# Will this change to a Trainium2 kernel pass its check?

The kernel runs 3 model parts in a row (vith, stable3, phimoe) on the 8 cores of one Trainium2 chip. It is written with Tile and Bass and kept as a source tree under src/, which a build step joins into one file. The check builds it, runs it in the instruction-level simulator with the race detector on, and compares the outputs with a reference. The source before the change passes.

## The change

~~~diff
--- a/src/common/consts.py
+++ b/src/common/consts.py
@@ -1,4 +1,4 @@
-from src.common.types import AX, BF, EPS, F32, NEG, OP
+from src.common.types import AX, BF, EPS, F32, I32, NEG, ONE, OP
 COLS = {"g_a": (0, 10), "b_a": (10, 10), "g_m": (20, 10), "b_m": (30, 10), "b_up": (40, 5), "g_s": (45, 20), "b_s": (65, 20), "g_p": (85, 16), "b_p": (101, 16)}
 TENSORS = {
     "eye": (0, (128, 128), BF, 0, 8),
@@ -24,7 +24,9 @@
     pool.affine_select(t.eye[:], t.zero[:], pattern=[[-1, 128]], compare_op=OP.not_equal, fill=1.0, base=0, channel_multiplier=1).then_inc(s.cst, 1)
     pool.affine_select(t.low[:], t.zero[:], pattern=[[-1, 128]], compare_op=OP.is_ge, fill=NEG, base=0, channel_multiplier=1)
     pool.affine_select(t.lowT[:], t.zero[:], pattern=[[1, 128]], compare_op=OP.is_ge, fill=NEG, base=0, channel_multiplier=-1)
-    pool.memset(t.qk[:], 1.0).then_inc(s.cst, 1)
+    for heads, pair in ((slice(0, 2), 0), (slice(2, 4), ONE)):
+        pool.memset(t.qk[:, :, heads, 80:82].bitcast(I32), pair)
+    pool.memset(t.qk[:, :, :, 82:].bitcast(I32), 0).then_inc(s.cst, 1)
     pool.affine_select(t.upper[:], t.zero[:], pattern=[[-1, 128]], compare_op=OP.is_ge, fill=1.0, base=0, channel_multiplier=1)
     pool.memset(t.one_all[:], 1.0).then_inc(s.cst, 1)
     dve.memset(t.eps[:, 0:1], EPS)
@@ -33,6 +35,7 @@
     dve.memset(t.sel[:], 0.0)
     dve.memset(t.rows4[:], 0.0)
     dve.memset(t.bcol[:], 0.0)
+    dve.memset(t.bcol_a[:], 0.0)
     dve.memset(t.v[:, :, :, 80:81], 1.0).then_inc(s.cst_d, 1)
 def make_sel(k):
     t, s, dve = k.t, k.s, k.dve
--- a/src/common/sections.py
+++ b/src/common/sections.py
@@ -1,6 +1,6 @@
 TILES = {
     "first": (
-        "eye low lowT one_row sel cols colf eps st mv rcp upper one_all zero b_qkv row_qkv hT xn w_raw w_qkv xs qk v "
+        "eye low lowT one_row sel cols colf eps st mv rcp upper one_all zero b_qkv row_qkv bcol_a hT xn w_raw w_qkv xs qk v "
         "qkT P w_o w_up w_down own b_o b_down xo got mix mT h2 h2T x1 all2 hid0 hid1 part0 part1 part2 inbox y0 n1 nT row3 "
         "bcol rows4 angles raw3 w3 tmp3 alln hn w_o3 gates gates_f chosen chosen_b count route pick pick_g back gates_all "
         "chosen_all w_gate0 w_gate1 w_gate1b w_upm cs sn P3a0 P3a1 P3b0 P3b1 part3 qkT3 qk3 v3 mix3 inbox3 mT3 rot turn "
--- a/src/common/sems.py
+++ b/src/common/sems.py
@@ -3,7 +3,7 @@
     "d_full", "d_free",
     "mark",
     "cst", "cst_d",
-    "colf", "wsc", "wsq",
+    "colf", "wsc", "wsv",
     "n_st", "n_ag", "n_sd", "n_rs", "n_xn",
     "rv",
     "cb_a", "cb_d",
--- a/src/common/types.py
+++ b/src/common/types.py
@@ -1,6 +1,7 @@
 from concourse import mybir
 BF, F32 = mybir.dt.bfloat16, mybir.dt.float32
 FN, OP, AX = mybir.ActivationFunctionType, mybir.AluOpType, mybir.AxisListType
+I32, ONE = mybir.dt.int32, 0x3F80
 EPS, SCALE, NEG = 1e-6, 0.111803399, -(2.0**100)
 ALL = [list(range(8))]
 
--- a/src/common/warm.py
+++ b/src/common/warm.py
@@ -8,5 +8,6 @@
     for _ in range(count):
         k.pe.matmul(k.pd[d % 2][:, 0, :], k.t.eye[:], data, start=True, stop=True)
 def table(k, fn):
+    k.act.wait_ge(k.s.cst_d, 1)
     k.act.activation(k.t.mv[:, 0, 7:8], k.t.eps[:, 0:1], fn)
 
--- a/src/stable3/attend.py
+++ b/src/stable3/attend.py
@@ -36,5 +36,5 @@
     pe.wait_ge(s.d_free, max(d - 1, 0))
     pieces = [(sums[:, h, :], tile(weights_of(k, i, h // 2), h % 2, j), T.v3[:, j, h, :], j == 0, j == i) for h in range(HEADS) for j in range(i + 1)]
     multiply(k, pieces).then_inc(s.d_full, 1)
-    return weigh(k, d, 2 + i, sums, 4, T.mix3[:, i, :320].rearrange("p (h e) -> p h e", e=80))
+    return weigh(k, d, 4 + i, sums, 4, T.mix3[:, i, :320].rearrange("p (h e) -> p h e", e=80))
 
--- a/src/stable3/qkv.py
+++ b/src/stable3/qkv.py
@@ -1,10 +1,8 @@
-from concourse import mybir
 from src.common.exchange import GAIN
 from src.common.flip import blocks
 from src.common.stream import N
-from src.common.types import OP
+from src.common.types import I32, ONE, OP
 from src.stable3.config import HEADS, KT
-I32, ONE = mybir.dt.int32, 0x3F80
 def order_tokens(k, g):
     s, T = k.s, k.t
     k.pool.wait_ge((s.r_n1, s.r_n2)[g], GAIN)
--- a/src/vith/attend.py
+++ b/src/vith/attend.py
@@ -1,30 +1,36 @@
 from src.common.flip import blocks
 from src.common.softmax import exp_scores, lift, neg_max, weigh
 from src.common.types import AX
-def row_max(k, h, i, d, after_a):
+def queries(n):
+    return n // 2, n % 2, slice(n % 2 * 384, n % 2 * 384 + 384)
+def row_max(k, n, i, d, after_a):
     T, ps = k.t, k.pd[d % 2]
+    h, u, _ = queries(n)
+    i += 3 * u
     k.pe.wait_ge(k.s.a_free, after_a)
-    pieces = [(ps[:, u, :384], T.qkT[:80, h, i * 128 : i * 128 + 128], T.qkT[:80, 2 + h, u * 384 : u * 384 + 384], True, True) for u in range(2)]
+    pieces = [(ps[:, x, :384], T.qkT[:, h, i * 128 : i * 128 + 128], T.qkT[:, 2 + h, x * 384 : x * 384 + 384], True, True) for x in range(2)]
     return neg_max(k, d, pieces, ps[:, :, :384], T.qk[:, i, h, 80:81], AX.XY)
-def lift_half(k, h, u, d, after):
+def lift_part(k, n, d, after):
     T, out = k.t, blocks(k.pd[d % 2], 3, 128)
+    h, u, cols = queries(n)
     rows = [T.qk[:, 3 * u + i, h, :] for i in range(3)]
-    return lift(k, d, after, out, rows, out[:81].rearrange("p i n -> p (i n)"), T.qkT[:81, h, u * 384 : u * 384 + 384])
-def weights(k, h, j, a, after):
+    return lift(k, d, max(after, d - 1), out, rows, out.rearrange("p i n -> p (i n)"), T.qkT[:, h, cols])
+def weights(k, n, j, a, after):
     T, ps = k.t, k.pa[a % 2]
+    h, _, cols = queries(n)
     k.pe.wait_ge(k.s.d_free, after)
-    pieces = [(ps[:, u, :384], T.qkT[:81, 2 + h, j * 128 : j * 128 + 128], T.qkT[:81, h, u * 384 : u * 384 + 384], True, True) for u in range(2)]
-    return exp_scores(k, a, pieces, [(T.P[:, h, j].rearrange("p (u n) -> p u n", u=2), ps[:, :, :384])])
-def values(k, h, js, d, after_a):
+    pieces = [(ps[:, x, :384], T.qkT[:, 2 + h, j * 256 + x * 128 : j * 256 + x * 128 + 128], T.qkT[:, h, cols], True, True) for x in range(2)]
+    return exp_scores(k, a, pieces, [(T.P[:, h, 2 * j : 2 * j + 2, cols], ps[:, :, :384])])
+def values(k, n, d, after_a):
     s, T, pe = k.s, k.t, k.pe
-    sums = k.pd[d % 2][:, 0, :486].rearrange("p (i e) -> p i e", e=81)
+    h, u, _ = queries(n)
+    sums = k.pd[d % 2][:, 0, :243].rearrange("p (i e) -> p i e", e=81)
     pe.wait_ge(s.a_free, after_a)
     pe.wait_ge(s.d_free, max(d - 1, 0))
-    for j in js:
-        for i in range(6):
-            op = pe.matmul(sums[:, i, :], T.P[:, h, j, i * 128 : i * 128 + 128], T.v[:, j, h, :], start=j == 0 and i == 0, stop=j == 5, skip_group_check=True)
-    if js[-1] < 5:
-        return d
+    for j in range(6):
+        for i in range(3):
+            lo = (3 * u + i) * 128
+            op = pe.matmul(sums[:, i, :], T.P[:, h, j, lo : lo + 128], T.v[:, j, h, :], start=j == 0 and i == 0, stop=j == 5, skip_group_check=True)
     op.then_inc(s.d_full, 1)
-    return weigh(k, d, h, sums, 6, T.mix[:, :, h * 80 : h * 80 + 80])
+    return weigh(k, d, n, sums, 3, T.mix[:, 3 * u : 3 * u + 3, h * 80 : h * 80 + 80])
 
--- a/src/vith/load.py
+++ b/src/vith/load.py
@@ -12,18 +12,22 @@
         load(k, f"x{i}", t.xs[:, i], I["vith_x"][i * 128 : i * 128 + 128, :])
     def w(n):
         load(k, f"w_{n}", t.w_raw[:, "qkv".index(n)], I[f"vith_w_{n}"].rearrange("(p j) n -> p j n", p=128))
+    def b(n):
+        row(k, f"b_{n}", t.b_qkv[:, "qkv".index(n)], I[f"vith_b_{n}"])
     x(0)
     x(1)
     column(k, "g_a", I["vith_g_a"])
     column(k, "b_a", I["vith_b_a"])
-    for n in "kv":
-        w(n)
-    for n in "kv":
-        row(k, f"b_{n}", t.b_qkv[:, "qkv".index(n)], I[f"vith_b_{n}"])
-    for i in range(2, 6):
-        x(i)
-    row(k, "b_q", t.b_qkv[:, 0], I["vith_b_q"])
     w("q")
+    w("k")
+    b("q")
+    b("k")
+    x(2)
+    x(3)
+    w("v")
+    b("v")
+    x(4)
+    x(5)
 def second(k):
     t, I = k.t, k.ins
     k.pid = k.sp.partition_id()
--- a/src/vith/order.py
+++ b/src/vith/order.py
@@ -17,83 +17,70 @@
     stable3_load.early(k)
     load.third(k)
     consts.make(k)
-    warm.start(k, 80)
+    warm.start(k, 70)
+    warm.table(k, FN.Exp)
     consts.make_sel(k)
     for t in range(2):
         embed.stats(k, t)
-    for t in range(2):
-        embed.center(k, t, 0)
+    embed.center(k, 0, 0)
+    prep.bias_columns(k)
     prep.to_float(k, 0, 20, N["b_a"], 1)
-    prep.scale_weights(k, k.dve, "kv", range(6), k.s.wsc)
-    prep.scale_weights(k, k.act, "kv", range(6, 10), k.s.wsc)
+    prep.scale_weights(k, k.dve, "qk", range(6), k.s.wsc)
+    prep.scale_weights(k, k.act, "qk", range(6, 10), k.s.wsc)
     exchange.hello(k)
+    embed.center(k, 1, 0)
+    embed.stats(k, 2)
     a = d = 0
-    flipped, held = [], []
+    flipped, rows = [], []
     for t in range(TILES):
         a = embed.flip_tile(k, t, a)
         flipped.append(a)
-        if 0 < t < 5:
+        if t == 0:
+            a = bias = prep.bias_row(k, "qk", a)
+        if t + 3 < TILES:
+            embed.stats(k, t + 3)
+        if 0 < t < TILES - 1:
             embed.center(k, t + 1, flipped[t - 1])
-        if t == 4:
-            prep.scale_weights(k, k.dve, "q", range(10), k.s.wsq)
-        if t in (0, 4):
-            part = "q" if t else "kv"
-            d = prep.bias_row(k, part, d)
-            prep.bias_row_out(k, part, d - 1)
+        if t >= 2:
+            a = qkv.columns(k, t - 2, a, rows[t - 2])
         if t >= 1:
-            a = qkv.project(k, "kv", t - 1, a, flipped[t - 1])
-            held.append(a)
-        if t + 2 < 6:
-            embed.stats(k, t + 2)
-        if t >= 2:
-            a = qkv.columns(k, "kv", t - 2, a, held[t - 2])
+            a = qkv.project(k, "qk", t - 1, a, max(bias, flipped[t - 1]))
+            rows.append(a)
+        if t == 1:
+            prep.scale_weights(k, k.act, "v", range(10), k.s.wsv)
+        if t == 2:
+            a = prep.bias_row(k, "v", a)
+        if t >= 3:
+            a = qkv.project(k, "v", t - 3, a, a)
     out_proj.add_bias(k)
-    a = qkv.project(k, "kv", 5, a, flipped[5])
-    held.append(a)
-    a = qkv.columns(k, "kv", 4, a, held[4])
-    a = qkv.project(k, "q", 0, a, 0)
-    a = qkv.columns(k, "kv", 5, a, held[5])
+    a = qkv.columns(k, 4, a, rows[4])
+    a = qkv.project(k, "qk", 5, a, flipped[5])
+    a = qkv.project(k, "v", 3, a, 0)
+    a = qkv.columns(k, 5, a, a - 1)
     return a, d
-MAXIMA = {1: [(0, 0)], 2: [(0, 1)], 3: [(0, 2), (1, 0)], 4: [(0, 3), (1, 1)], 5: [(0, 4)]}
 def attention(k, a, d):
-    cols = []
-    for t in range(TILES):
-        rows = a if t else a - 1
-        if t < 5:
-            a = qkv.project(k, "q", t + 1, a, 0)
-        a = qkv.columns(k, "q", t, a, rows)
-        cols.append(a)
-        for h, i in MAXIMA.get(t, []):
-            d = attend.row_max(k, h, i, d, cols[t - 1])
-        if t == 4:
-            d = attend.lift_half(k, 0, 0, d, d - 1)
-    warm.table(k, FN.Exp)
-    d = attend.row_max(k, 0, 5, d, a)
-    d = attend.row_max(k, 1, 2, d, a)
-    first = d = attend.lift_half(k, 0, 1, d, d - 1)
-    d = attend.row_max(k, 1, 3, d, a)
-    prep.to_float(k, 20, 45, N["b_down"], 2)
-    weights.bias_columns(k)
-    prep.to_float(k, 45, 117, N["b_p"], 3)
-    for j in range(3):
-        a = attend.weights(k, 0, j, a, first)
-        if j < 2:
-            d = attend.row_max(k, 1, 4 + j, d, a - 1)
-    d = attend.lift_half(k, 1, 0, d, d - 1)
-    a = attend.weights(k, 0, 3, a, first)
-    second = d = attend.lift_half(k, 1, 1, d, d - 1)
-    for j in range(4, 6):
-        a = attend.weights(k, 0, j, a, first)
-    held = a
-    for j in range(6):
-        a = attend.weights(k, 1, j, a, second)
-        if j < 3:
-            d = attend.values(k, 0, (2 * j, 2 * j + 1), d, held)
-        elif j == 3:
-            d = attend.values(k, 1, (0, 1, 2), d, a - 1)
-        else:
-            d = attend.values(k, 1, (j - 1,), d, a - 1)
-    d = attend.values(k, 1, (5,), d, a)
+    cols, sums, held = a, None, None
+    for i in range(3):
+        d = attend.row_max(k, 0, i, d, cols)
+        if i < 2:
+            a = qkv.project(k, "v", 4 + i, a, 0)
+    for n in range(4):
+        scored = d
+        if n < 3:
+            d = attend.row_max(k, n + 1, 0, d, cols)
+        d = lifted = attend.lift_part(k, n, d, scored)
+        if n:
+            d = attend.values(k, n - 1, d, held)
+        for j in range(3):
+            a = attend.weights(k, n, j, a, lifted)
+            if n < 3 and j < 2:
+                d = attend.row_max(k, n + 1, j + 1, d, cols)
+        held = a
+        if n == 2:
+            prep.to_float(k, 20, 45, N["b_down"], 2)
+            weights.bias_columns(k)
+            prep.to_float(k, 45, 117, N["b_p"], 3)
+    d = attend.values(k, 3, d, held)
     return a, d
 def owner(k, a, d):
     out_proj.send_mix(k, d)
--- a/src/vith/out_proj.py
+++ b/src/vith/out_proj.py
@@ -8,7 +8,6 @@
     for n in ("b_o", *(f"own{i}" for i in range(6))):
         pool.wait_ge(s.ld[N[n] % 16], 16 * (N[n] // 16 + 1))
     pool.wait_ge(s.n_xn, 6)
-    pool.wait_ge(s.wsq, 1)
     pool.tensor_tensor(T.xo[:], T.own[:], T.b_o[:], OP.add).then_inc(s.xo, 1)
 def send_mix(k, after_d):
     k.pool.wait_ge(k.s.hello, GAIN)
--- a/src/vith/plan.py
+++ b/src/vith/plan.py
@@ -1,7 +1,8 @@
 from src.common.types import BF, F32
 TENSORS = {
     "b_qkv": (2848, (1, 3, 160), BF, 0, 0),
-    "row_qkv": (3808, (1, 3, 160), BF, 0, 0),
+    "row_qkv": (3808, (128, 3, 160), BF, 0, 0),
+    "bcol_a": (4768, (128, 10, 32), BF, 0, 0),
     "hT": (16384, (128, 10, 768), BF, 0, 0),
     "xn": (31744, (128, 2, 1280), BF, 0, 0),
     "w_raw": (44544, (128, 3, 10, 160), BF, 0, 0),
@@ -35,7 +36,7 @@
     "n1": (186496, (96, 1280), BF, 3, 5),
     "nT": (189056, (128, 2, 10, 32), BF, 3, 6),
 }
-FIRST = ["x0", "x1", "g_a", "b_a", "w_k", "w_v", "b_k", "b_v", "x2", "x3", "x4", "x5", "b_q", "w_q"]
+FIRST = ["x0", "x1", "g_a", "b_a", "w_q", "w_k", "b_q", "b_k", "x2", "x3", "w_v", "b_v", "x4", "x5"]
 SECOND = [f"own{t}" for t in range(6)] + ["g_m", "b_m", "b_up", "b_o", "b_down"]
 W_O = ["w_o0", "w_o1"]
 THIRD = ["w_up", "w_down"]
--- a/src/vith/prep.py
+++ b/src/vith/prep.py
@@ -1,7 +1,7 @@
 from src.common.consts import COLS, col
 from src.common.stream import N
 from src.common.types import FN, OP
-PARTS = {"q": slice(0, 1), "kv": slice(1, 3)}
+PARTS = {"qk": slice(0, 2), "v": slice(2, 3)}
 def to_float(k, lo, hi, last, count):
     for i in range(max(last - 15, 0), last + 1):
         k.dve.wait_ge(k.s.ld[i % 16], 16 * (i // 16 + 1))
@@ -17,21 +17,23 @@
         else:
             op = eng.tensor_scalar(out, raw, col(k, "g_a", j), None, OP.mult)
     op.then_inc(sem, 1)
-def bias_row(k, part, d):
-    s, t, pe = k.s, k.t, k.pe
-    out = k.pd[d % 2][:1, 0, : 160 * len(part)]
-    for n in ("b_a", *(f"w_{n}" for n in part)):
-        pe.wait_ge(s.ld[N[n] % 16], 16 * (N[n] // 16 + 1))
-    pe.wait_ge(s.d_free, max(d - 1, 0))
+def bias_columns(k):
+    lo, n = COLS["b_a"][0], N["b_a"]
+    k.dve.wait_ge(k.s.ld[n % 16], 16 * (n // 16 + 1))
+    k.dve.tensor_copy(k.t.bcol_a[:, :, 0], k.t.cols[:, lo : lo + 10])
+def bias_row(k, part, a):
+    s, t, pe, act, slot = k.s, k.t, k.pe, k.act, k.pa[a % 2]
+    n = 160 * len(part)
+    for x in (*(f"w_{x}" for x in part), *(f"b_{x}" for x in part)):
+        pe.wait_ge(s.ld[N[x] % 16], 16 * (N[x] // 16 + 1))
+    pe.wait_ge(s.colf, 1)
+    pe.wait_ge(s.a_free, max(a - 1, 0))
     for j in range(10):
-        op = pe.matmul(out, t.cols[:, COLS["b_a"][0] + j : COLS["b_a"][0] + j + 1], t.w_raw[:, PARTS[part], j], start=j == 0, stop=j == 9)
-    op.then_inc(s.d_full, 1)
-    return d + 1
-def bias_row_out(k, part, d):
-    s, dve = k.s, k.dve
-    for n in part:
-        dve.wait_ge(s.ld[N[f"b_{n}"] % 16], 16 * (N[f"b_{n}"] // 16 + 1))
-    dve.wait_ge(s.d_full, d + 1)
-    out, b = (x[:, PARTS[part]].rearrange("p s n -> p (s n)") for x in (k.t.row_qkv, k.t.b_qkv))
-    dve.tensor_tensor(out, k.pd[d % 2][:1, 0, : 160 * len(part)], b, OP.add).then_inc(s.d_free, 1)
+        rows = slice(32 * (j % 4), 32 * (j % 4) + 32)
+        pe.matmul(slot[rows, 0, :n], t.bcol_a[:, j, :], t.w_raw[:, PARTS[part], j], start=j < 4, stop=j > 5 and j != 8)
+    b = t.b_qkv[:, PARTS[part]].rearrange("p s n -> p (s n)")
+    pe.matmul(slot[:32, 0, :n], t.eye[:1, :32], b, start=False, stop=True).then_inc(s.a_full, 1)
+    act.wait_ge(s.a_full, a + 1)
+    act.copy(t.row_qkv[:, PARTS[part]].rearrange("p s n -> p (s n)"), slot[:, 0, :n]).then_inc(s.a_free, 1)
+    return a + 1
 
--- a/src/vith/qkv.py
+++ b/src/vith/qkv.py
@@ -5,29 +5,23 @@
     s, T, pe, act = k.s, k.t, k.pe, k.act
     out = k.pa[a % 2][:, 0, : 160 * len(part)]
     pe.wait_ge(s.a_free, max(a - 1, after_a))
-    pe.wait_ge(s.wsc if part == "kv" else s.wsq, 2 if part == "kv" else 1)
+    pe.wait_ge(s.wsc if part == "qk" else s.wsv, 2 if part == "qk" else 1)
     for j in range(KT):
         pe.matmul(out, T.hT[:, j, t * 128 : t * 128 + 128], T.w_qkv[:, PARTS[part], j], start=j == 0, stop=False)
-    pe.wait_ge(s.d_free, 1 if part == "kv" else 2)
-    pe.matmul(out, T.one_row[:], T.row_qkv[:, PARTS[part]].rearrange("p s n -> p (s n)"), start=False, stop=True).then_inc(s.a_full, 1)
+    pe.matmul(out, T.rows4[:], T.row_qkv[:, PARTS[part]].rearrange("p s n -> p (s n)"), start=False, stop=True).then_inc(s.a_full, 1)
     act.wait_ge(s.cst, 3)
     act.wait_ge(s.a_full, a + 1)
     heads = out.rearrange("p (h e) -> p h e", e=80)
-    if part == "kv":
-        act.copy(T.qk[:, t, 2:, :80], heads[:, :2])
-        act.copy(T.v[:, t, :, :80], heads[:, 2:]).then_inc(s.a_free, 1)
-    else:
-        act.copy(T.qk[:, t, :2, :80], heads).then_inc(s.a_free, 1)
+    act.copy(T.qk[:, t, :, :80] if part == "qk" else T.v[:, t, :, :80], heads).then_inc(s.a_free, 1)
     return a + 1
-def columns(k, part, t, a, after_a):
+def columns(k, t, a, after_a):
     s, T = k.s, k.t
-    h0 = 2 if part == "kv" else 0
-    out = blocks(k.pa[a % 2], 2, 128)
+    out = blocks(k.pa[a % 2], 4, 128)
     k.pe.wait_ge(s.a_free, max(a - 1, after_a))
-    for i in range(2):
-        op = k.pe.transpose(out[:, i, :], T.qk[:, t, h0 + i, :], T.eye[:])
+    for i in range(4):
+        op = k.pe.transpose(out[:, i, :], T.qk[:, t, i, :], T.eye[:])
     op.then_inc(s.a_full, 1)
     k.act.wait_ge(s.a_full, a + 1)
-    k.act.copy(T.qkT[:81, h0 : h0 + 2, t * 128 : t * 128 + 128], out[:81]).then_inc(s.a_free, 1)
+    k.act.copy(T.qkT[:, :, t * 128 : t * 128 + 128], out).then_inc(s.a_free, 1)
     return a + 1
 
~~~

## Review

The change rewrites the vith attention phase, its semaphores and the constants. This read asks where rows4, sel, eye, cols and colf lie and what make and make_sel write to them on which engine.

~~~text
$ cat -n src/common/consts.py | sed -n '1,48p'
1	from src.common.types import AX, BF, EPS, F32, NEG, OP
2	COLS = {"g_a": (0, 10), "b_a": (10, 10), "g_m": (20, 10), "b_m": (30, 10), "b_up": (40, 5), "g_s": (45, 20), "b_s": (65, 20), "g_p": (85, 16), "b_p": (101, 16)}
3	TENSORS = {
4	    "eye": (0, (128, 128), BF, 0, 8),
5	    "low": (256, (128, 128), BF, 0, 8),
6	    "lowT": (512, (128, 128), BF, 0, 8),
7	    "one_row": (768, (1, 128), BF, 0, 8),
8	    "rows4": (13760, (128, 128), BF, 0, 8),
9	    "sel": (1024, (128, 2, 32), BF, 0, 8),
10	    "cols": (1152, (128, 117), BF, 0, 8),
11	    "colf": (1408, (128, 117), F32, 0, 8),
12	    "eps": (1888, (128, 2), F32, 0, 8),
13	    "st": (1920, (128, 3, 4, 6), F32, 0, 8),
14	    "mv": (2208, (128, 3, 8), F32, 0, 8),
15	    "rcp": (2304, (128, 2, 8), F32, 0, 8),
16	    "upper": (7840, (128, 128), BF, 0, 8),
17	    "one_all": (8096, (128, 128), BF, 0, 8),
18	    "zero": (8384, (128, 128), F32, 0, 0),
19	}
20	def make(k):
21	    t, s, dve, pool = k.t, k.s, k.dve, k.pool
22	    pool.memset(t.zero[:], 0.0).then_inc(s.cst, 1)
23	    pool.wait_ge(s.cst, 1)
24	    pool.affine_select(t.eye[:], t.zero[:], pattern=[[-1, 128]], compare_op=OP.not_equal, fill=1.0, base=0, channel_multiplier=1).then_inc(s.cst, 1)
25	    pool.affine_select(t.low[:], t.zero[:], pattern=[[-1, 128]], compare_op=OP.is_ge, fill=NEG, base=0, channel_multiplier=1)
26	    pool.affine_select(t.lowT[:], t.zero[:], pattern=[[1, 128]], compare_op=OP.is_ge, fill=NEG, base=0, channel_multiplier=-1)
27	    pool.memset(t.qk[:], 1.0).then_inc(s.cst, 1)
28	    pool.affine_select(t.upper[:], t.zero[:], pattern=[[-1, 128]], compare_op=OP.is_ge, fill=1.0, base=0, channel_multiplier=1)
29	    pool.memset(t.one_all[:], 1.0).then_inc(s.cst, 1)
30	    dve.memset(t.eps[:, 0:1], EPS)
31	    dve.memset(t.eps[:, 1:2], -0.5)
32	    dve.memset(t.one_row[:], 1.0)
33	    dve.memset(t.sel[:], 0.0)
34	    dve.memset(t.rows4[:], 0.0)
35	    dve.memset(t.bcol[:], 0.0)
36	    dve.memset(t.v[:, :, :, 80:81], 1.0).then_inc(s.cst_d, 1)
37	def make_sel(k):
38	    t, s, dve = k.t, k.s, k.dve
39	    dve.wait_ge(s.cst, 2)
40	    dve.wait_ge(s.cst_d, 1)
41	    for c in range(4):
42	        dve.memset(t.rows4[32 * c : 32 * c + 1, :], 1.0)
43	    with k.nc.allow_low_precision("sums of 0 and 1"):
44	        for i in range(2):
45	            op = dve.tensor_reduce(t.sel[:, i, i * 16 : i * 16 + 16], t.eye[:].rearrange("p (r q) -> p q r", q=16), AX.X, OP.add)
46	    op.then_inc(s.cst_d, 1)
47	def col(k, name, j, rows=slice(0, 128)):
48	    return k.t.colf[rows, COLS[name][0] + j : COLS[name][0] + j + 1]
~~~

This read asks at which offsets and for which sections the vith tensors lie.

~~~text
$ cat -n src/vith/plan.py | sed -n '1,41p'
1	from src.common.types import BF, F32
2	TENSORS = {
3	    "b_qkv": (2848, (1, 3, 160), BF, 0, 0),
4	    "row_qkv": (3808, (1, 3, 160), BF, 0, 0),
5	    "hT": (16384, (128, 10, 768), BF, 0, 0),
6	    "xn": (31744, (128, 2, 1280), BF, 0, 0),
7	    "w_raw": (44544, (128, 3, 10, 160), BF, 0, 0),
8	    "w_qkv": (54144, (128, 3, 10, 160), BF, 0, 0),
9	    "xs": (190336, (128, 6, 1280), BF, 0, 0),
10	    "qk": (36864, (128, 6, 4, 128), BF, 0, 1),
11	    "v": (63744, (128, 6, 2, 81), BF, 0, 1),
12	    "qkT": (65696, (128, 4, 768), BF, 0, 1),
13	    "P": (16384, (128, 2, 6, 768), BF, 1, 1),
14	    "w_o": (75776, (128, 10, 1280), BF, 0, 2),
15	    "w_up": (139776, (128, 10, 640), BF, 0, 4),
16	    "w_down": (152576, (128, 5, 1280), BF, 0, 5),
17	    "own": (165376, (96, 1280), BF, 0, 2),
18	    "b_o": (205696, (96, 1280), BF, 0, 2),
19	    "b_down": (208256, (96, 1280), BF, 0, 3),
20	    "xo": (190336, (96, 1280), F32, 1, 2),
21	    "got": (167936, (96, 8, 160), BF, 1, 2),
22	    "mix": (170496, (128, 6, 160), BF, 1, 2),
23	    "mT": (172416, (128, 10, 96), BF, 2, 2),
24	    "h2": (174336, (96, 1280), BF, 2, 2),
25	    "h2T": (176896, (128, 3, 10, 2, 16), BF, 2, 4),
26	    "x1": (178816, (96, 1280), F32, 2, 6),
27	    "all2": (16384, (128, 3, 8, 10, 2, 16), BF, 2, 4),
28	    "hid0": (50944, (128, 5, 256), BF, 3, 5),
29	    "hid1": (53504, (128, 5, 256), BF, 3, 4),
30	    "part0": (56064, (128, 1280), BF, 3, 4),
31	    "part1": (58624, (128, 1280), BF, 3, 6),
32	    "part2": (61184, (128, 1280), BF, 3, 6),
33	    "inbox": (64256, (128, 2, 2, 1280), BF, 3, 6),
34	    "y0": (183936, (96, 1280), BF, 3, 8),
35	    "n1": (186496, (96, 1280), BF, 3, 5),
36	    "nT": (189056, (128, 2, 10, 32), BF, 3, 6),
37	}
38	FIRST = ["x0", "x1", "g_a", "b_a", "w_k", "w_v", "b_k", "b_v", "x2", "x3", "x4", "x5", "b_q", "w_q"]
39	SECOND = [f"own{t}" for t in range(6)] + ["g_m", "b_m", "b_up", "b_o", "b_down"]
40	W_O = ["w_o0", "w_o1"]
41	THIRD = ["w_up", "w_down"]
~~~

This read asks which waits and increments lift, neg_max, exp_scores and weigh carry.

~~~text
$ cat -n src/common/softmax.py | sed -n '1,38p'
1	from src.common.types import FN, OP, SCALE
2	def multiply(k, pieces):
3	    for out, lhsT, rhs, start, stop in pieces:
4	        op = k.pe.matmul(out, lhsT, rhs, start=start, stop=stop)
5	    return op
6	def neg_max(k, d, pieces, scores, out, axis):
7	    s = k.s
8	    k.pe.wait_ge(s.d_free, max(d - 1, 0))
9	    multiply(k, pieces).then_inc(s.d_full, 1)
10	    k.dve.wait_ge(s.d_full, d + 1)
11	    k.dve.tensor_reduce(out, scores, axis, OP.max, negate=True).then_inc(s.d_free, 1)
12	    return d + 1
13	def lift(k, d, after, blocks, sources, moved, out):
14	    s = k.s
15	    k.pe.wait_ge(s.d_free, after)
16	    for i, src in enumerate(sources):
17	        op = k.pe.transpose(blocks[:, i, :], src, k.t.eye[:])
18	    op.then_inc(s.d_full, 1)
19	    k.dve.wait_ge(s.d_full, d + 1)
20	    k.dve.tensor_copy(out, moved).then_inc(s.d_free, 1)
21	    return d + 1
22	def exp_scores(k, a, pieces, moves):
23	    s = k.s
24	    k.pe.wait_ge(s.a_free, max(a - 1, 0))
25	    multiply(k, pieces).then_inc(s.a_full, 1)
26	    k.act.wait_ge(s.a_full, a + 1)
27	    for out, scores in moves:
28	        op = k.act.activation(out, scores, FN.Exp, scale=SCALE)
29	    op.then_inc(s.a_free, 1)
30	    return a + 1
31	def weigh(k, d, n, sums, count, out):
32	    s, dve = k.s, k.dve
33	    r = k.t.rcp[:, n % 2, :count]
34	    dve.wait_ge(s.d_full, d + 1)
35	    dve.reciprocal(r, sums[:, :, 80]).then_inc(s.rv, 1)
36	    dve.wait_ge(s.rv, n + 1)
37	    dve.tensor_tensor(out, sums[:, :, :80], r.unsqueeze(2).to_broadcast([128, count, 80]), OP.mult).then_inc(s.d_free, 1)
38	    return d + 1
~~~

The three reads showed the offsets and the waits. The memsets of rows4 carry no increment of their own; the later DVE memset of v in make and the last tensor_reduce in make_sel signal cst_d. row_qkv ends at 4768, so bcol_a would take 4768 to 5408. Hazards named so far: a neighbour on that range, rows4 or bcol_a read by PE unordered, the count of a_free, the old wsq wait of pool, the count n of rv. What do the flips, statistics and centring wait for and increment?

~~~text
$ cat -n src/vith/embed.py | sed -n '1,24p'
1	from src.common import norm
2	from src.common.flip import blocks, flip
3	from src.common.stream import N
4	ROWS = slice(0, 128)
5	def stats(k, t):
6	    n = N[f"x{t}"]
7	    k.dve.wait_ge(k.s.ld[n % 16], 16 * (n // 16 + 1))
8	    norm.root(k, t, ROWS, norm.part(k, t, k.t.xs[:, t], ROWS, 1280, range(4)))
9	def center(k, t, after_a):
10	    k.dve.wait_ge(k.s.a_full, after_a)
11	    norm.center(k, t, k.t.xs[:, t], ROWS, k.t.xn[:, t % 2])
12	def flip_tile(k, t, a):
13	    s, pe, act = k.s, k.pe, k.act
14	    pe.wait_ge(s.n_xn, t + 1)
15	    pe.wait_ge(s.a_free, max(a - 1, 0))
16	    slot = k.pa[a % 2]
17	    for u in range(2):
18	        op = flip(k, blocks(slot[:, u : u + 1], 5, 128), k.t.xn[:, t % 2], ROWS, range(5 * u, 5 * u + 5), 10)
19	    op.then_inc(s.a_full, 1)
20	    act.wait_ge(s.a_full, a + 1)
21	    for u in range(2):
22	        op = act.copy(k.t.hT[:, 5 * u : 5 * u + 5, t * 128 : t * 128 + 128], blocks(slot[:, u : u + 1], 5, 128))
23	    op.then_inc(s.a_free, 1)
24	    return a + 1
~~~

The plan of vith placed xo over the first part of xs, and add_bias waits for n_xn and, before the change, wsq. This read asks what add_bias and send_mix order and which tiles they touch.

~~~text
$ cat -n src/vith/out_proj.py | sed -n '1,47p'
1	from src.common.exchange import GAIN, push
2	from src.common.flip import blocks, flip
3	from src.common.stream import N
4	from src.common.types import OP
5	ROWS = slice(0, 96)
6	def add_bias(k):
7	    s, T, pool = k.s, k.t, k.pool
8	    for n in ("b_o", *(f"own{i}" for i in range(6))):
9	        pool.wait_ge(s.ld[N[n] % 16], 16 * (N[n] // 16 + 1))
10	    pool.wait_ge(s.n_xn, 6)
11	    pool.wait_ge(s.wsq, 1)
12	    pool.tensor_tensor(T.xo[:], T.own[:], T.b_o[:], OP.add).then_inc(s.xo, 1)
13	def send_mix(k, after_d):
14	    k.pool.wait_ge(k.s.hello, GAIN)
15	    k.pool.wait_ge(k.s.d_free, after_d)
16	    push(k, k.t.got[:], k.t.mix[:], k.s.r_mix, k.s.t_mix, rearrange="R (S p) t c -> S (t p) R c")
17	def flip_mix(k, a, d):
18	    s, T, pe = k.s, k.t, k.pe
19	    src = T.got[:].rearrange("p r c -> p (r c)")
20	    pe.wait_ge(s.r_mix, GAIN)
21	    halves = blocks(k.pa[a % 2], 5, 96), blocks(k.pd[d % 2], 5, 96)
22	    pe.wait_ge(s.a_free, max(a - 1, 0))
23	    flip(k, halves[0], src, ROWS, range(5), 10).then_inc(s.a_full, 1)
24	    pe.wait_ge(s.d_free, max(d - 1, 0))
25	    flip(k, halves[1], src, ROWS, range(5, 10), 10).then_inc(s.d_full, 1)
26	    k.act.wait_ge(s.a_full, a + 1)
27	    k.act.copy(T.mT[:, :5], halves[0]).then_inc(s.a_free, 1)
28	    k.dve.wait_ge(s.d_full, d + 1)
29	    k.dve.tensor_copy(T.mT[:, 5:], halves[1]).then_inc(s.d_free, 1)
30	    return a + 1, d + 1
31	def project(k, c, d, after_a, after_d):
32	    s, T, pe = k.s, k.t, k.pe
33	    ps, cols = k.pd[d % 2], slice(c * 640, c * 640 + 640)
34	    pe.wait_ge(s.a_free, after_a)
35	    pe.wait_ge(s.d_free, max(d - 1, after_d))
36	    for n in ("w_o0", "w_o1"):
37	        pe.wait_ge(s.ld[N[n] % 16], 16 * (N[n] // 16 + 1))
38	    for u in range(2):
39	        lo = c * 640 + u * 320
40	        for j in range(10):
41	            op = pe.matmul(ps[ROWS, u, :320], T.mT[:, j, :], T.w_o[:, j, lo : lo + 320], start=j == 0, stop=j == 9)
42	    op.then_inc(s.d_full, 1)
43	    k.dve.wait_ge(s.xo, 1)
44	    k.dve.wait_ge(s.d_full, d + 1)
45	    x1, xo = (x[:, cols].rearrange("p (u n) -> p u n", u=2) for x in (T.x1, T.xo))
46	    k.dve.tensor_tensor(x1, ps[ROWS, :, :320], xo, OP.add).then_inc(s.d_free, 1)
47	    return d + 1
~~~

The constants gave each tile an offset and two section numbers without their meaning. This read asks how the arena places tiles and handles the section numbers.

~~~text
$ cat -n src/common/arena.py | sed -n '1,26p'
1	from concourse import mybir
2	from src.common.consts import TENSORS as CONSTS
3	from src.phimoe.plan import TENSORS as PHIMOE
4	from src.stable3.plan import TENSORS as STABLE3
5	from src.vith.plan import TENSORS as VITH
6	BASE, END = 16640, 229344
7	TABLE = {**CONSTS, **VITH, **STABLE3, **PHIMOE}
8	def size(shape, dtype):
9	    n = mybir.dt.size(dtype)
10	    for d in shape[1:]:
11	        n *= d
12	    return n
13	def check_plan():
14	    rows = [(o, o + size(sh, dt), a, b, n) for n, (o, sh, dt, a, b) in TABLE.items()]
15	    for i, (lo, hi, a, b, n) in enumerate(rows):
16	        assert lo % 32 == 0 and BASE + hi <= END, (n, lo, hi)
17	        for lo2, hi2, a2, b2, m in rows[:i]:
18	            assert hi <= lo2 or hi2 <= lo or b < a2 or b2 < a, f"{n} {lo}-{hi} phases {a}-{b} and {m} {lo2}-{hi2} phases {a2}-{b2}"
19	def place(k):
20	    check_plan()
21	    nc = k.nc
22	    k.close.enter_context(nc.sbuf_tensor("arena", [128, END - BASE], mybir.dt.uint8))
23	    k.t = type("Tensors", (), {})()
24	    for name, (offset, shape, dtype, _, _) in TABLE.items():
25	        setattr(k.t, name, nc.alloc_sbuf_tensor_at(name, list(shape), dtype, offset=BASE + offset))
26	    k.pa, k.pd = ([nc.alloc_psum_tensor(f"{r}{i}", [128, 2, 512], mybir.dt.float32) for i in range(2)] for r in ("pa", "pd"))
~~~

The plan of vith showed its tensors but not those of the other models that may lie between 4768 and 5408 or over other moved accesses. This grep asks for the placement of tensors, with shape, in the plan of stable3.

~~~text
$ grep -rnE '": \([0-9]+, \(' src/stable3/plan.py
3:    "row3": (9856, (128, 2, 480), BF, 2, 7),
4:    "bcol": (11776, (128, 20, 32), BF, 0, 2),
5:    "cs": (15616, (128, 4, 20), BF, 0, 7),
6:    "sn": (15776, (128, 4, 20), BF, 0, 7),
7:    "angles": (15936, (128, 2, 4, 10), BF, 0, 7),
8:    "raw3": (101376, (128, 3, 2, 10, 320), BF, 0, 3),
9:    "w3": (31744, (128, 10, 3, 320), BF, 2, 7),
10:    "tmp3": (195456, (128, 2, 960), F32, 2, 3),
11:    "alln": (190336, (128, 2, 8, 10, 32), BF, 4, 6),
12:    "hn": (200576, (128, 10, 512), BF, 4, 7),
13:    "w_o3": (16384, (128, 3, 2560), BF, 5, 7),
14:    "P3a0": (53504, (128, 2, 384), BF, 5, 7),
15:    "P3a1": (55040, (128, 2, 384), BF, 5, 7),
16:    "P3b0": (56576, (128, 2, 512), BF, 5, 7),
17:    "P3b1": (186496, (128, 2, 512), BF, 6, 7),
18:    "qkT3": (133120, (128, 8, 512), BF, 5, 7),
19:    "qk3": (141312, (128, 4, 8, 128), BF, 5, 7),
20:    "v3": (149504, (128, 4, 4, 81), BF, 5, 7),
21:    "part3": (152576, (128, 2, 2560), BF, 6, 7),
22:    "y1": (178816, (96, 2560), BF, 7, 9),
23:    "y1b": (20480, (96, 2560), BF, 8, 9),
24:    "mix3": (4768, (128, 4, 384), BF, 4, 7),
25:    "inbox3": (165376, (128, 2, 2560), BF, 5, 9),
26:    "mT3": (175616, (128, 2, 3, 128), BF, 5, 7),
27:    "rot": (210816, (128, 2, 8, 20), F32, 5, 7),
28:    "turn": (2848, (128, 2, 8, 20), F32, 5, 7),
~~~

The tensors of phimoe have not been shown yet. This read asks where they lie, above all any at 4768 to 5408 and any over w_raw, w_qkv, hT and xs.

~~~text
$ cat -n src/phimoe/plan.py | sed -n '1,44p'
1	from concourse import mybir
2	from src.common.types import BF, F32
3	from src.phimoe.config import PIECES
4	TENSORS = {
5	    "gates": (8352, (128, 2, 2), BF, 0, 8),
6	    "gates_all": (8896, (128, 2, 16), BF, 0, 8),
7	    "chosen_all": (8960, (128, 2, 16), BF, 4, 8),
8	    "gates_f": (11808, (128, 4), F32, 4, 8),
9	    "chosen": (11840, (128, 4), F32, 4, 8),
10	    "chosen_b": (11872, (128, 4), BF, 4, 8),
11	    "count": (11904, (128, 1), mybir.dt.int32, 4, 8),
12	    "route": (11936, (128, 72), F32, 4, 8),
13	    "pick": (12224, (128, 2, 128), BF, 4, 8),
14	    "pick_g": (12736, (128, 2, 128), BF, 4, 8),
15	    "back": (13248, (128, 256), BF, 4, 8),
16	    "w_gate0": (75776, (128, 16, 448), BF, 3, 8),
17	    "w_gate1": (90112, (128, 12, 448), BF, 3, 8),
18	    "w_gate1b": (100864, (128, 4, 448), BF, 4, 8),
19	    "w_upm": (104448, (128, 2, 16, 448), BF, 4, 8),
20	    "w_dn_b": (62720, (128, 3, 2048), BF, 7, 8),
21	    "w_dn_a": (31744, (128, 4, 2048), BF, 8, 8),
22	    "h": (58624, (64, 2048), BF, 7, 7),
23	    "hall": (190336, (128, 2, 2048), BF, 7, 8),
24	    "hid_rows": (4768, (128, 512), BF, 8, 8),
25	    "sg": (48128, (128, 448), F32, 8, 8),
26	    "hid4": (29696, (128, 4, 128), BF, 8, 8),
27	    "hxT": (25600, (128, 16, 128), BF, 8, 8),
28	    "yx": (53504, (128, 2048), BF, 8, 9),
29	    "backs0": (50944, (128, 8, 128), BF, 6, 9),
30	    "backs1": (162816, (128, 8, 128), BF, 6, 9),
31	    "inbox4": (200576, (128, 8, 256), BF, 8, 9),
32	    "res": (198528, (128, 2, 256), BF, 7, 9),
33	    "y2": (199552, (128, 2, 256), BF, 8, 9),
34	    "part4": (133120, (128, 2, 2048), BF, 8, 9),
35	    "yx2": (141312, (128, 2048), BF, 8, 9),
36	    "extra": (145408, (128, 2048), BF, 8, 9),
37	    "back2": (149504, (128, 256), BF, 8, 9),
38	}
39	EARLY = ["g_p", "b_p", "gates", "gates_all"]
40	FIRST = [f"gate0{i}" for i in range(PIECES)] + [f"gate1{i}" for i in range(PIECES - 2)]
41	MIDDLE = [f"gate1{i}" for i in range(PIECES - 2, PIECES)] + [f"up{x}{i}" for i in range(2) for x in range(2)]
42	MIDDLE_B = [f"up{x}{i}" for i in range(2, PIECES) for x in range(2)]
43	LATE_B = [f"dn1{j}" for j in range(3)]
44	LATE_A = [f"dn0{j}{h}" for j in range(3) for h in range(2)] + ["dn03", "dn13"]
~~~

No tensor in the plans shares 4768 to 5408 in phase 0; mix3 begins in phase 4 and hid_rows in phase 8. New hazard: stats runs three tiles ahead while st and mv hold three slots. Which slot do part, root and center use, and do n_st, n_ag, n_sd or n_rs order them?

~~~text
$ cat -n src/common/norm.py | sed -n '1,21p'
1	from src.common.types import EPS, OP
2	def part(k, n, x, rows, width, quarters):
3	    w = width // 4
4	    for i in quarters:
5	        op = k.dve.bn_stats(k.t.st[rows, n % 3, i, :], x[:, i * w : (i + 1) * w])
6	    return op
7	def root(k, n, rows, last):
8	    s, dve = k.s, k.dve
9	    st, mv = k.t.st[rows, n % 3], k.t.mv[rows, n % 3]
10	    last.then_inc(s.n_st, 1)
11	    dve.wait_ge(s.n_st, n + 1)
12	    dve.bn_aggr(mv[:, 0:2], st[:]).then_inc(s.n_ag, 1)
13	    k.pool.wait_ge(s.n_ag, n + 1)
14	    mv = k.t.mv[:, n % 3]
15	    k.pool.tensor_tensor(mv[:, 3:4], mv[:, 1:2], k.t.eps[:, 0:1], OP.add).then_inc(s.n_sd, 1)
16	    k.pool.wait_ge(s.n_sd, n + 1)
17	    k.pool.tensor_tensor(mv[:, 2:3], mv[:, 3:4], k.t.eps[:, 1:2], OP.pow).then_inc(s.n_rs, 1)
18	def center(k, n, x, rows, out):
19	    mv = k.t.mv[rows, n % 3]
20	    k.dve.wait_ge(k.s.n_rs, n + 1)
21	    k.dve.tensor_scalar(out, x, mv[:, 0:1], mv[:, 2:3], OP.subtract, OP.mult).then_inc(k.s.n_xn, 1)
~~~

root and center use slot n%3 of st and mv, center(t) stands before stats(t+3) on DVE, and the n_rs wait of center with the n_st and n_ag waits of root covers the earlier reads of the slot, so that hazard closes. The diff showed part of scale_weights and to_float. This read asks which waits and increments both hold, on which engine the scaling runs, and who signals colf.

~~~text
$ cat -n src/vith/prep.py | sed -n '1,36p'
1	from src.common.consts import COLS, col
2	from src.common.stream import N
3	from src.common.types import FN, OP
4	PARTS = {"q": slice(0, 1), "kv": slice(1, 3)}
5	def to_float(k, lo, hi, last, count):
6	    for i in range(max(last - 15, 0), last + 1):
7	        k.dve.wait_ge(k.s.ld[i % 16], 16 * (i // 16 + 1))
8	    k.dve.tensor_copy(k.t.colf[:, lo:hi], k.t.cols[:, lo:hi]).then_inc(k.s.colf, 1)
9	def scale_weights(k, eng, part, js, sem):
10	    for n in part:
11	        eng.wait_ge(k.s.ld[N[f"w_{n}"] % 16], 16 * (N[f"w_{n}"] // 16 + 1))
12	    eng.wait_ge(k.s.colf, 1)
13	    for j in js:
14	        out, raw = (x[:, PARTS[part], j] for x in (k.t.w_qkv, k.t.w_raw))
15	        if eng is k.act:
16	            op = eng.activation(out, raw, FN.Copy, scale=col(k, "g_a", j))
17	        else:
18	            op = eng.tensor_scalar(out, raw, col(k, "g_a", j), None, OP.mult)
19	    op.then_inc(sem, 1)
20	def bias_row(k, part, d):
21	    s, t, pe = k.s, k.t, k.pe
22	    out = k.pd[d % 2][:1, 0, : 160 * len(part)]
23	    for n in ("b_a", *(f"w_{n}" for n in part)):
24	        pe.wait_ge(s.ld[N[n] % 16], 16 * (N[n] // 16 + 1))
25	    pe.wait_ge(s.d_free, max(d - 1, 0))
26	    for j in range(10):
27	        op = pe.matmul(out, t.cols[:, COLS["b_a"][0] + j : COLS["b_a"][0] + j + 1], t.w_raw[:, PARTS[part], j], start=j == 0, stop=j == 9)
28	    op.then_inc(s.d_full, 1)
29	    return d + 1
30	def bias_row_out(k, part, d):
31	    s, dve = k.s, k.dve
32	    for n in part:
33	        dve.wait_ge(s.ld[N[f"b_{n}"] % 16], 16 * (N[f"b_{n}"] // 16 + 1))
34	    dve.wait_ge(s.d_full, d + 1)
35	    out, b = (x[:, PARTS[part]].rearrange("p s n -> p (s n)") for x in (k.t.row_qkv, k.t.b_qkv))
36	    dve.tensor_tensor(out, k.pd[d % 2][:1, 0, : 160 * len(part)], b, OP.add).then_inc(s.d_free, 1)
~~~

weights.bias_columns stands in src/stable3/weights.py. This read asks what it writes and when raw3 and w3 are touched.

~~~text
$ cat -n src/stable3/weights.py | sed -n '1,35p'
1	from src.common.consts import COLS, col
2	from src.common.stream import N
3	from src.common.types import FN, OP
4	def combine(k, j):
5	    s, T, act, dve = k.s, k.t, k.act, k.dve
6	    if j == 0:
7	        act.wait_ge(s.colf, 3)
8	        for n in ("q0", "k0", "v0"):
9	            act.wait_ge(s.ld[N[n] % 16], 16 * (N[n] // 16 + 1))
10	        for n in ("q1", "k1", "v1"):
11	            dve.wait_ge(s.ld[N[n] % 16], 16 * (N[n] // 16 + 1))
12	    act.wait_ge(s.cb_d, max(j - 1, 0))
13	    tmp = T.tmp3[:, j % 2].rearrange("p (s c) -> p s c", s=3)
14	    act.activation(tmp, T.raw3[:, :, 0, j, :], FN.Copy, scale=col(k, "g_s", j)).then_inc(s.cb_a, 1)
15	    dve.wait_ge(s.cb_a, j + 1)
16	    dve.scalar_tensor_tensor(T.w3[:, j], T.raw3[:, :, 1, j, :], col(k, "g_s", 10 + j), tmp, OP.mult, OP.add).then_inc(s.cb_d, 1)
17	def bias_columns(k):
18	    n = N["b_s"]
19	    k.dve.wait_ge(k.s.ld[n % 16], 16 * (n // 16 + 1))
20	    lo = COLS["b_s"][0]
21	    k.dve.tensor_copy(k.t.bcol[:, :, 0], k.t.cols[:, lo : lo + 20])
22	def bias(k, a):
23	    s, T, pe, act, slot = k.s, k.t, k.pe, k.act, k.pa[a % 2]
24	    pe.wait_ge(s.colf, 3)
25	    for n in ("q0", "q1", "k0", "k1", "v0", "v1"):
26	        pe.wait_ge(s.ld[N[n] % 16], 16 * (N[n] // 16 + 1))
27	    pe.wait_ge(s.a_free, max(a - 1, 0))
28	    for b in range(2):
29	        for n in range(20):
30	            rows = slice(32 * (n % 4), 32 * (n % 4) + 32)
31	            op = pe.matmul(slot[rows, b, :480], T.bcol[:, n, :], T.raw3[:, :, n // 10, n % 10, b * 160 : b * 160 + 160], start=n < 4, stop=n >= 16)
32	    op.then_inc(s.a_full, 1)
33	    act.wait_ge(s.a_full, a + 1)
34	    act.copy(T.row3[:], slot[:, :, :480]).then_inc(s.a_free, 1)
35	    return a + 1
~~~

The memsets of qk in the change write words of 32 bits over bfloat16 pairs. How does the stable3 file write and then read the same layout of columns 80 to 127?

~~~text
$ cat -n src/stable3/qkv.py | sed -n '1,77p'
1	from concourse import mybir
2	from src.common.exchange import GAIN
3	from src.common.flip import blocks
4	from src.common.stream import N
5	from src.common.types import OP
6	from src.stable3.config import HEADS, KT
7	I32, ONE = mybir.dt.int32, 0x3F80
8	def order_tokens(k, g):
9	    s, T = k.s, k.t
10	    k.pool.wait_ge((s.r_n1, s.r_n2)[g], GAIN)
11	    for t in range(2 * g, 2 * g + 2):
12	        src = T.alln[:, g, :, :, t % 2 * 16 : t % 2 * 16 + 16].rearrange("p r j q -> p j r q")
13	        k.pool.tensor_copy(T.hn[:, :, t * 128 : t * 128 + 128].rearrange("p j (r q) -> p j r q", r=8), src).then_inc(s.hn, 1)
14	def prepare(k, after_a):
15	    T, pool = k.t, k.pool
16	    pool.memset(T.mix3[:, :, 320:], 0.0)
17	    for n in ("cos", "sin"):
18	        pool.wait_ge(k.s.ld[N[n] % 16], 16 * (N[n] // 16 + 1))
19	    for h in range(2):
20	        half = slice(h * 10, h * 10 + 10)
21	        pool.tensor_copy(T.cs[:, :, half], T.angles[:, 0])
22	        pool.tensor_scalar(T.sn[:, :, half], T.angles[:, 1], 2.0 * h - 1.0, None, OP.mult)
23	    pool.wait_ge(k.s.a_full, after_a)
24	    pool.memset(T.v3[:, :, :, 80:81], 1.0)
25	    pool.memset(T.qk3[:, :, :HEADS, 80:82].bitcast(I32), 0)
26	    pool.memset(T.qk3[:, :, HEADS:, 80:82].bitcast(I32), ONE)
27	    pool.memset(T.qk3[:, :, :, 82:].bitcast(I32), 0).then_inc(k.s.cst_d, 1)
28	def project(k, part, t, n, js=range(KT)):
29	    s, T, pe, act = k.s, k.t, k.pe, k.act
30	    slot, parts = k.pa[n % 2], {"qk": (0, 1), "v": (2,)}[part]
31	    if js[0] == 0:
32	        pe.wait_ge(s.hn, t + 1)
33	        pe.wait_ge(s.cb_d, 10)
34	        pe.wait_ge(s.a_free, max(n - 1, 0))
35	    for j in js:
36	        tokens = T.hn[:, j, t * 128 : t * 128 + 128]
37	        for u, x in enumerate(parts):
38	            pe.matmul(slot[:, u, :320], tokens, T.w3[:, j, x], start=j == 0, stop=False)
39	    if js[-1] < KT - 1:
40	        return n
41	    for u, x in enumerate(parts):
42	        op = pe.matmul(slot[:, u, :320], T.rows4[:], T.row3[:, :, x * 160 : x * 160 + 160], start=False, stop=True)
43	    op.then_inc(s.a_full, 1)
44	    act.wait_ge(s.cst_d, 3)
45	    act.wait_ge(s.a_full, n + 1)
46	    heads = slot[:, : len(parts), :320].rearrange("p s (h e) -> p s h e", e=80)
47	    if part == "v":
48	        act.copy(T.v3[:, t, :, :80], heads[:, 0]).then_inc(s.a_free, 1)
49	    else:
50	        act.wait_ge(s.rp, 2 * max(t - 1, 0))
51	        rot, rest = (x.rearrange("p (s h) e -> p s h e", s=2) for x in (T.rot[:, t % 2], T.qk3[:, t]))
52	        act.copy(rot, heads[:, :, :, :20])
53	        act.copy(rest[:, :, :, 20:80], heads[:, :, :, 20:]).then_inc(s.a_free, 1)
54	    return n + 1
55	def rotate(k, t, after_a):
56	    s, T, dve = k.s, k.t, k.dve
57	    cs, sn = (x[:, t, :].unsqueeze(1).to_broadcast([128, 8, 20]) for x in (T.cs, T.sn))
58	    rot, turn = T.rot[:, t % 2], T.turn
59	    dve.wait_ge(s.cst_d, 3)
60	    dve.wait_ge(s.a_free, after_a)
61	    dve.wait_ge(s.rp, 2 * t)
62	    dve.tensor_tensor(turn[:, 0], rot, cs, OP.mult)
63	    dve.tensor_tensor(turn[:, 1, :, :10], rot[:, :, 10:], sn[:, :, :10], OP.mult)
64	    dve.tensor_tensor(turn[:, 1, :, 10:], rot[:, :, :10], sn[:, :, 10:], OP.mult).then_inc(s.rp, 1)
65	    dve.wait_ge(s.rp, 2 * t + 1)
66	    dve.tensor_tensor(T.qk3[:, t, :, :20], turn[:, 0], turn[:, 1], OP.add).then_inc(s.rp, 1)
67	def columns(k, t, a):
68	    s, T = k.s, k.t
69	    out = blocks(k.pa[a % 2], 8, 128)
70	    k.pe.wait_ge(s.rp, 2 * t + 2)
71	    k.pe.wait_ge(s.a_free, max(a - 1, 0))
72	    for i in range(8):
73	        op = k.pe.transpose(out[:, i, :], T.qk3[:, t, i, :], T.eye[:])
74	    op.then_inc(s.a_full, 1)
75	    k.act.wait_ge(s.a_full, a + 1)
76	    k.act.copy(T.qkT3[:, :, t * 128 : t * 128 + 128], out).then_inc(s.a_free, 1)
77	    return a + 1
~~~

stable3 writes and reads the paired columns like the changed qk. The PE tile position of the one-row matmul with eye[:1, :32], which closes the bias sum next to 32-column groups, stays open and is weighed as a small risk. What does the check return on the changed kernel?

## Verdict

1. The change scales q and k together, sums the bias in four row groups, and splits attention into four half-head steps.
2. Memory: bcol_a is 10*32*2 = 640 bytes, 4768 to 5408, phase 0; mix3 (phase 4) and hid_rows (phase 8) come later. P covers hT, but the ACT exponentials wait for a_full of score products that PE issues after the last v projection.
3. bcol_a and rows4: DVE writes both before to_float signals colf; PE waits for colf 1 in bias_row. ACT wrote row_qkv before a_free, which the projections wait for.
4. Statistics: slot n%3. center(t) precedes stats(t+3) on DVE, and pool waits for n_ag of the later tile, so the rstd of tile t is read first. center(t+1) waits for flip t-1.
5. qk: query columns 80 and 81 start at 0, key column 80 at 1.0, columns 82 on at 0; cst still reaches 3 after them. Maxima read unlifted query tiles; lift waits for scored.
6. values waits for held, and send_mix for d. rv counts 0 to 3, then 4+i in stable3, matching n+1.
7. Dropping wsq leaves n_xn 6, after which xs under xo is no longer read. FIRST matches the load order.
8. Open: the PE tile position of the one-row bias product, and the rounding of four bfloat16 partial rows. stable3 bias uses the same row groups; likely both hold.

Forecast: passes.

## The check

~~~text
tile_stack_vith_stable3_phimoe.py: 45 modules, 1688 lines
Relative error of output 0 in the simulator: 3.503e-03
Relative error of output 1 in the simulator: 5.013e-03
Relative error of output 2 in the simulator: 6.032e-03
1 passed
~~~

## What the pass rests on

The changed kernel passed, with relative errors of 3.503e-03, 5.013e-03 and 6.032e-03, which does not settle why. Each lift overwrites query columns of qkT in place, as before the change, and the weights calls that follow read them. Is the d_free wait at the head of weights in src/vith/attend.py what orders the two, and what does the check report without it?

The d_free wait in weights, with lifted as its count, holds PE until DVE has copied the lifted queries, with the negated maxima in column 80, into qkT[:, h, cols]. For n = 0 no values call stands between lift_part and the first weights call, and the a_free wait in exp_scores orders PE only after ACT. Without the d_free wait PE may multiply these columns of qkT while DVE writes them, so the race detector should report a data race on qkT between the DVE tensor_copy and the PE matmul.

~~~diff
--- a/src/vith/attend.py
+++ b/src/vith/attend.py
@@ -18,7 +18,6 @@
 def weights(k, n, j, a, after):
     T, ps = k.t, k.pa[a % 2]
     h, _, cols = queries(n)
-    k.pe.wait_ge(k.s.d_free, after)
     pieces = [(ps[:, x, :384], T.qkT[:, 2 + h, j * 256 + x * 128 : j * 256 + x * 128 + 128], T.qkT[:, h, cols], True, True) for x in range(2)]
     return exp_scores(k, a, pieces, [(T.P[:, h, 2 * j : 2 * j + 2, cols], ps[:, :, :384])])
 def values(k, n, d, after_a):
~~~

The build should succeed and the simulator run should end in a data race from the race detector on qkT, between the tensor_copy of lift on DVE and a score matmul of weights on PE; a deadlock is not likely.

~~~text
tile_stack_vith_stable3_phimoe.py: 45 modules, 1687 lines
E   concourse.bass_interp.WorkerRaceCondition: Worker process crashed during simulation: 1 (exit code 1), 2 (exit code 1), 3 (exit code 1), 4 (exit code 1), 5 (exit code 1), 6 (exit code 1), 7 (exit code 1), 8 (exit code 1)
E   Worker 1 raised bass_rust.RaceCondition: Single-core race (core 0)
E   WRITE(timed_kernel/qkT_119) without proper synchronization with prior op READ(timed_kernel/qkT_119) which is PE instruction #321, but this WRITE is only synchronized with PE instructions through #319.
E   Prior Instruction I-906 :  PE Matmult out=[dt.float32@pa0_set+512:[[1024, 128], [1, 384]]] in=[dt.bfloat16@timed_kernel/qkT_119_set:[[3072, 128], [1, 384]], dt.bfloat16@timed_kernel/qkT_119_set+1664:[[3072, 128], [1, 128]]] start_tensor_calc=True stop_tensor_calc=True tile_size=(128, 128) tile_position=(0, 0)  update:S[a_full]++1 layer=timed_kernel
E   Current Instruction I-903 : DVE TensorCopy wait:S[d_full]>=5 out=[dt.bfloat16@timed_kernel/qkT_119_set:[[3072, 128], [1, 384]]] in=[dt.bfloat16@pd0_set:[[2048, 128], [1, 384]]]  update:S[d_free]++1 layer=timed_kernel
E   Prior READ AP: PhysicalAccessPattern(ap=[[3072, 128], [1, 384]], offset=0, dtype=dt.bfloat16, dynamic_ap_info=None, memref='timed_kernel/qkT_119', memsetref='timed_kernel/qkT_119_set', shape_register=None, bass_ap=None)
E   Current WRITE AP: PhysicalAccessPattern(ap=[[3072, 128], [1, 384]], offset=0, dtype=dt.bfloat16, dynamic_ap_info=None, memref='timed_kernel/qkT_119', memsetref='timed_kernel/qkT_119_set', shape_register=None, bass_ap=None)
E   Shadow view of prior READ:378
E   Shadow view of current WRITE:378
E   Prior Instruction Traceback:
E     File "test_sim_stack_vith_stable3_phimoe.py", line 1161, in test_tile_stack_vith_stable3_phimoe
E       _rtest()
E     File "test_sim_stack_vith_stable3_phimoe.py", line 867, in test_tile_stack_vith_stable3_phimoe
E       _ret = tile_stack_vith_stable3_phimoe_kernel(tc, ins, outs)
E     File "src/main.py:13, in tile_stack_vith_stable3_phimoe_kernel
E       schedule__run(common_kernel__open_kernel(tc, ins, outs))
E     File "src/schedule.py:26, in schedule__run
E       a, d = vith_order__attention(k, a, d)
E     File "src/vith/order.py:75, in vith_order__attention
E       a = vith_attend__weights(k, n, j, a, lifted)
E     File "src/vith/attend.py:22, in vith_attend__weights
E       return common_softmax__exp_scores(k, a, pieces, [(T.P[:, h, 2 * j : 2 * j + 2, cols], ps[:, :, :384])])
E     File "src/common/softmax.py:25, in common_softmax__exp_scores
E       common_softmax__multiply(k, pieces).then_inc(s.a_full, 1)
E     File "src/common/softmax.py:4, in common_softmax__multiply
E       op = k.pe.matmul(out, lhsT, rhs, start=start, stop=stop)
E   Current Instruction Traceback:
E     File "test_sim_stack_vith_stable3_phimoe.py", line 1161, in test_tile_stack_vith_stable3_phimoe
E       _rtest()
E     File "test_sim_stack_vith_stable3_phimoe.py", line 867, in test_tile_stack_vith_stable3_phimoe
E       _ret = tile_stack_vith_stable3_phimoe_kernel(tc, ins, outs)
E     File "src/main.py:13, in tile_stack_vith_stable3_phimoe_kernel
E       schedule__run(common_kernel__open_kernel(tc, ins, outs))
E     File "src/schedule.py:26, in schedule__run
E       a, d = vith_order__attention(k, a, d)
E     File "src/vith/order.py:71, in vith_order__attention
E       d = lifted = vith_attend__lift_part(k, n, d, scored)
E     File "src/vith/attend.py:17, in vith_attend__lift_part
E       return common_softmax__lift(k, d, max(after, d - 1), out, rows, out.rearrange("p i n -> p (i n)"), T.qkT[:, h, cols])
E     File "src/common/softmax.py:20, in common_softmax__lift
E       k.dve.tensor_copy(out, moved).then_inc(s.d_free, 1)
E   caused by RuntimeError: in instruction I-903: OpDebugInfo(OpDebugInfoData { op_name: None, tensorizer_id: None, filename: Some("tile_stack_vith_stable3_phimoe.py"), lineno: Some(306), bass_funcname: Some("common_softmax__lift"), kernel_name: Some("test_tile_stack_vith_stable3_phimoe:timed_kernel"), 
E   (The other workers' errors are in this exception's `raised`, and on stderr.)
1 failed
~~~

## Why

In src/vith/attend.py, lift_part has DVE copy the lifted queries into qkT[:, h, cols], and weights has PE multiply those same columns. In the changed kernel the d_free wait at the head of weights, with the count lifted, holds PE until that copy has signalled. With the wait the check passed; with that line alone removed, worker 1 raised RaceCondition on qkT, between a PE Matmult of weights (the prior read) and the DVE TensorCopy of lift (the write). This bears out that one order; the runs do not isolate the other parts of the change, such as the row-group bias sum, the dropped wsq wait or the rv index 4 + i. In these runs, the weights products, meant to read qkT query columns after DVE rewrote them, held with a d_free wait covering the copy and raced without it.

Read before the verdict: src/common/consts.py:1-48, src/vith/plan.py:1-41, src/common/softmax.py:1-38, src/vith/embed.py:1-24, src/vith/out_proj.py:1-47, src/common/arena.py:1-26, src/phimoe/plan.py:1-44, src/common/norm.py:1-21, src/vith/prep.py:1-36, src/stable3/weights.py:1-35, src/stable3/qkv.py:1-77.
